# Will this change to a Trainium2 kernel pass its check?

The kernel runs 3 model parts in a row (bertl, mixerl, mpt1b) on the 8 cores of one Trainium2 chip. It is written with Tile and Bass and kept as a source tree under src/, which a build step joins into one file. The check builds it, runs it in the instruction-level simulator with the race detector on, and compares the outputs with a reference. The source before the change passes.

## The change

~~~diff
--- a/src/bertl/loads.py
+++ b/src/bertl/loads.py
@@ -9,7 +9,7 @@
     x = load_first(k)
     wq, wk, wv = (by_partition(k, f"w_{n}", w[f"bertl_w_{n}"]) for n in "qkv")
     issue(k, x[:2] + wq + x[2:4] + wk + x[4:] + wv)
-    k.keep("columns_a", Columns(k, "a", {n: w[f"bertl_{n}"] for n in ("b_q", "b_k", "b_v")}, nc.gpsimd))
+    k.keep("columns_a", Columns(k, "a", {n: w[f"bertl_{n}"] for n in ("b_q", "b_k", "b_v")}, nc.scalar))
     load_rest(k)
 def load_late(k):
     w, nc = k.ins, k.nc
--- a/src/bertl/norm_m.py
+++ b/src/bertl/norm_m.py
@@ -3,10 +3,11 @@
 from src.common.reduce import OwnerSum
 from src.common.weave import Done, Idle, Need, Step
 def finish(k, which, total, rows):
-    n2, y0 = k.buf(f"n2_{which}"), k.keep(f"y0_{which}", k.buf(f"y0_{which}"))
+    n2, every = k.buf(f"n2_{which}"), k.keep(f"y0_all_{which}", k.buf(f"y0_all_{which}"))
+    y0 = k.keep(f"y0_{which}", every[:rows, 0, :])
     v = total.value()
     mean, rstd = norm.stats(k, v, rows, EPS)
-    norm.affine(k, y0[:rows, :], v, mean, rstd, k["row_gm"][:rows, :], k["row_bm"][:rows, :], n2[:rows, :])
+    norm.affine(k, y0, v, mean, rstd, k["row_gm"][:rows, :], k["row_bm"][:rows, :], n2[:rows, :])
     return Step(v=4.2)
 def first(k):
     yield Need("x1c1")
--- a/src/bertl/plan.py
+++ b/src/bertl/plan.py
@@ -46,10 +46,8 @@
     "rcv_rest": Buf((128, 4, 1024), "norm", "mffn"),
     "n2_first": Buf((96, 1024), "norm", "norm", F32),
     "n2_rest": Buf((64, 1024), "chan", "mffn", F32),
-    "y0_first": Buf((96, 1024), "norm", "end"),
-    "y0_rest": Buf((64, 1024), "chan", "end"),
-    "y0_all_first": Buf((96, 8, 1024), "mffn", "end"),
-    "y0_all_rest": Buf((64, 8, 1024), "p.up", "end"),
+    "y0_all_first": Buf((96, 8, 1024), "norm", "end"),
+    "y0_all_rest": Buf((128, 4, 1024), "chan", "end"),
     "row_gm": Buf((128, 1024), "load", "mffn"),
     "row_bm": Buf((128, 1024), "load", "mffn"),
 }
--- a/src/common/banks.py
+++ b/src/common/banks.py
@@ -7,8 +7,8 @@
         self.pairs, self.singles, self.rest = pool("pairs", PAIRS), pool("singles", SINGLES), pool("rest", REST)
     def pair(self):
         return self.pairs.tile([128, 2, 512], F32, tag="pair", name="pair")
-    def single(self):
-        return self.singles.tile([128, 512], F32, tag="single", name="single")
+    def single(self, shape=(128, 512), dtype=F32):
+        return self.singles.tile(list(shape), dtype, tag="single", name="single")
     def misc(self, shape=(128, 512), dtype=F32):
         return self.rest.tile(list(shape), dtype, tag="misc", name="misc")
 
--- a/src/common/columns.py
+++ b/src/common/columns.py
@@ -12,7 +12,7 @@
         issue(k, loads, engine)
     def flip(self):
         k, n = self.k, self.at
-        ps = k.banks.misc((128, 1024), mybir.dt.bfloat16)
+        ps = k.banks.single((128, 1024), mybir.dt.bfloat16)
         k.nc.tensor.transpose(ps[:, :n], self.raw[:n, :], k.consts.eye[:n, :n])
         k.nc.vector.tensor_copy(out=self.cols[:, :n], in_=ps[:, :n])
 
--- a/src/common/exchange.py
+++ b/src/common/exchange.py
@@ -1,4 +1,7 @@
-from src.common.tokens import GROUP
+from concourse import mybir
+from src.common.routes import ARMS, engines_from, rank_of, route
+from src.common.tokens import CORES, GROUP
+POOL = mybir.EngineType.Pool
 def _send(k, dst, src, stream, last, **word):
     with k.tc.collective(replica_groups=GROUP, shared_outs=[dst], sems=2, stream=stream) as cc:
         arrived, read = cc.sems
@@ -9,4 +12,19 @@
     _send(k, dst, src, stream, last, rearrange=pattern, sizes=sizes or None)
 def to_all(k, dst, src, pattern="R p f -> S p R f", stream="main", last=False, **sizes):
     _send(k, dst, src, stream, last, repeat=pattern, sizes=sizes or None)
+def to_first(k, every, rows, stream, last=False):
+    b = every.shape[0] // rows
+    mine = every[:rows, 0, :]
+    with k.tc.collective(replica_groups=GROUP, shared_outs=[every], sems=2, stream=stream, alternate_barrier_sems=True) as cc:
+        arrived, read = cc.sems
+        for arm in k.tc.SwitchCoreId([POOL], n=ARMS):
+            r = rank_of(arm)
+            if r == 0:
+                cc.wait_entry_barrier(synchronizes=[every])
+                cc.wait_inc(arrived, sum(engines_from(arm, x) for x in range(1, CORES)), acquire=[every])
+                continue
+            pid, routing_id, mask = route(arm, 0)
+            there = every[r % b * rows : (r % b + 1) * rows, r // b, :]
+            cc.remote_dma(there, mine, remote_sem=arrived, pid=pid, routing_id=routing_id, dma_engine_mask=mask, local_sem=read)
+            cc.wait_inc(read, mask.bit_count(), acquire_for_writing=[mine], block_collective=last)
 
--- a/src/common/outputs.py
+++ b/src/common/outputs.py
@@ -1,12 +1,18 @@
-from src.common.exchange import to_all
+from concourse import mybir
+from src.common.exchange import to_first
+from src.common.routes import ARMS, rank_of
 from src.common.tokens import OWN, gathered_rows
-def gather(k, name, rows, stream="out", last=False):
-    every = k.buf(name)
-    to_all(k, every, rows, "R p c -> S p R c", stream=stream, last=last)
-    return every
-def store(k, every, views):
-    for n, dst in enumerate(views):
-        k.nc.sync.dma_start(out=dst, in_=every[n * OWN : (n + 1) * OWN, :, :])
+SP = mybir.EngineType.SP
+def send_out(k, every, views, stream="out", last=False):
+    rows = OWN * len(views)
+    b = every.shape[0] // rows
+    to_first(k, every, rows, stream, last)
+    for arm in k.tc.SwitchCoreId([SP], n=ARMS):
+        if rank_of(arm) == 0:
+            for n, dst in enumerate(views):
+                for x in range(b):
+                    at = x * rows + n * OWN
+                    k.nc.sync.dma_start(out=dst.rearrange("q (s b) d -> q b s d", b=b)[:, x, :, :], in_=every[at : at + OWN, :, :])
 def natural(out, tiles):
     return [gathered_rows(out, t) for t in tiles]
 
--- /dev/null
+++ b/src/common/routes.py
@@ -0,0 +1,13 @@
+from concourse.replica_groups import get_dma_mask_from_physical, logical_to_physical_core_id
+from src.common.tokens import CORES
+ARMS = 128
+def rank_of(arm):
+    return arm.logical % CORES
+def physical(arm, rank):
+    return logical_to_physical_core_id(arm.logical - rank_of(arm) + rank)
+def route(arm, rank):
+    to = physical(arm, rank)
+    return to % CORES, arm.pa.rid, get_dma_mask_from_physical(physical(arm, rank_of(arm)), to)
+def engines_from(arm, rank):
+    return get_dma_mask_from_physical(physical(arm, rank), physical(arm, rank_of(arm))).bit_count()
+
--- a/src/common/weave.py
+++ b/src/common/weave.py
@@ -39,7 +39,6 @@
             lane.need = op
         elif isinstance(op, Done):
             self.events[op.event] = max(self.now, lane.last) + op.lag
-            print('WEAVE', op.event, 'emit %.1f ready %.1f v %.1f s %.1f idle %.1f' % (self.now, self.events[op.event], self.clock['v'], self.clock['s'], self.idle))
         else:
             self.now += op.pe
             lane.last = self.now
--- a/src/mixerl/channel_ffn.py
+++ b/src/mixerl/channel_ffn.py
@@ -31,8 +31,9 @@
         if which == "crit":
             yield Need(f"m_{which}{t}")
         yield total.add_tile(lo // 16 + t, rcv[:, t, :])
-    y1 = k.keep(f"y1_{which}", k.buf(f"y1_{which}"))
-    k.nc.vector.tensor_tensor(out=y1[:hi, :], in0=total.value(), in1=k["x2"][:hi, :], op=mybir.AluOpType.add)
+    every = k.keep(f"y1_all_{which}", k.buf(f"y1_all_{which}"))
+    y1 = k.keep(f"y1_{which}", every[:hi, 0, :])
+    k.nc.vector.tensor_tensor(out=y1, in0=total.value(), in1=k["x2"][:hi, :], op=mybir.AluOpType.add)
     yield Step(v=1.3)
     yield Done(f"y1_{which}")
 
--- a/src/mixerl/plan.py
+++ b/src/mixerl/plan.py
@@ -31,9 +31,7 @@
     "hid2_rest": Buf((128, 4, 4, 128), Y, "p.up"),
     "part2_rest": Buf((128, 4, 1024), Y, "p.up"),
     "rcv2_rest": Buf((128, 4, 1024), Y, "p.up"),
-    "y1_crit": Buf((CRIT, 1024), Y, "end"),
-    "y1_rest": Buf((ROWS, 1024), Y, "end"),
-    "y1_all_crit": Buf((CRIT, 8, 1024), "p.up", "end"),
-    "y1_all_rest": Buf((ROWS - CRIT, 8, 1024), "p.up", "end"),
+    "y1_all_crit": Buf((128, 2, 1024), Y, "end"),
+    "y1_all_rest": Buf((ROWS, 8, 1024), "p.up", "end"),
 }
 
--- a/src/mpt1b/mlp.py
+++ b/src/mpt1b/mlp.py
@@ -1,7 +1,7 @@
 from concourse import mybir
 from src.common.exchange import to_owners
 from src.common.ffn import down_unit, up_unit
-from src.common.outputs import gather, store
+from src.common.outputs import send_out
 from src.common.reduce import OwnerSum
 from src.common.tokens import OWN
 from src.common.weave import Done, Need, Step
@@ -21,7 +21,8 @@
         to_owners(k, rcv[:, c, :, :], part[:, c, :, :], "R (S q) i c -> S (R q) i c", stream=f"rs{c}", last=True, q=16)
         yield Done(f"p{c}", 3.0)
 def finish(k):
-    y2 = k.buf("y2")
+    every = k.buf("y2_all")
+    y2 = every[:ROWS, 0, :]
     for c in range(2):
         yield Need(f"p{c}")
         total = OwnerSum(k, ROWS, 2)
@@ -31,5 +32,5 @@
         k.nc.vector.tensor_tensor(out=out, in0=total.value(), in1=k["y1_crit"][:ROWS, :], op=mybir.AluOpType.add)
         yield Step(v=1.3)
     rows = [k.outs[2][t * 128 : (t + 1) * 128, :].rearrange("(r q) d -> q r d", q=OWN) for t in range(2)]
-    store(k, gather(k, "y2_all", y2, last=True), rows)
+    send_out(k, every, rows, last=True)
 
--- a/src/mpt1b/plan.py
+++ b/src/mpt1b/plan.py
@@ -1,15 +1,14 @@
 from src.common.arena import Buf
 from src.mpt1b.config import ROWS
 BUFFERS = {
-    **{f"w_pup{n}": Buf((128, 4, 1024), "att", "p.up") for n in range(4)},
-    **{f"w_pdown{n}": Buf((128, 2, 2048), "att" if n < 1 else "ffn5", "p.down") for n in range(4)},
+    **{f"w_pup{n}": Buf((128, 4, 1024), "ffn", "p.up") for n in range(4)},
+    **{f"w_pdown{n}": Buf((128, 2, 2048), "ffn5" if n < 2 else "mffn", "p.down") for n in range(4)},
     "n3": Buf((ROWS, 1024), "mffn", "mffn"),
     "n3T": Buf((128, 16, ROWS), "mffn", "p.up"),
     "n3_all": Buf((128, 8, 16, ROWS), "mffn", "p.up"),
     "hid3T": Buf((128, 8, 2, 128), "p.up", "p.down"),
     "part3": Buf((128, 2, 2, 1024), "p.down", "end"),
     "rcv3": Buf((128, 2, 2, 1024), "p.down", "end"),
-    "y2": Buf((ROWS, 2048), "p.down", "end"),
-    "y2_all": Buf((ROWS, 8, 2048), "p.down", "end"),
+    "y2_all": Buf((128, 2, 2048), "p.down", "end"),
 }
 
--- a/src/schedule.py
+++ b/src/schedule.py
@@ -1,6 +1,6 @@
 from concourse import mybir
 from src.bertl import ffn as bffn, loads as bloads, norm_m, oproj, qkv, scores, softmax
-from src.common.outputs import gather, natural, store
+from src.common.outputs import natural, send_out
 from src.common.warm import warm
 from src.common.weave import Idle, Need, Weaver
 from src.mixerl import channel_ffn, channel_norm, fold, loads as mloads, token_mix, token_norm
@@ -21,22 +21,20 @@
     yield Idle("v")
     yield fold.fold(k)
 def late_loads(k):
-    yield Need("v1")
+    yield Need("x1_1")
     ploads.load_up(k, range(4))
-    ploads.load_down(k, range(1))
-    yield Need("x1_1")
-    ploads.load_down(k, range(1, 4))
-def send_out(k, name, rows, out, tiles, last=False):
-    store(k, gather(k, name, rows, last=last), natural(k.outs[out], tiles))
+    ploads.load_down(k, range(2))
+    yield Need("h2_rest")
+    ploads.load_down(k, range(2, 4))
 def outputs(k):
     yield Need("h2_rest")
-    send_out(k, "y0_all_first", k["y0_first"], 0, range(6))
+    send_out(k, k["y0_all_first"], natural(k.outs[0], range(6)))
     yield Need("n3")
     yield Need("y0_rest")
-    send_out(k, "y0_all_rest", k["y0_rest"], 0, range(6, 10))
-    send_out(k, "y1_all_crit", k["y1_crit"], 1, range(2))
+    send_out(k, k["y0_all_rest"], natural(k.outs[0], range(6, 10)))
+    send_out(k, k["y1_all_crit"], natural(k.outs[1], range(2)))
     yield Need("y1_rest")
-    send_out(k, "y1_all_rest", k["y1_rest"][32:, :], 1, range(2, 6), last=True)
+    send_out(k, k["y1_all_rest"][32:, :, :], natural(k.outs[1], range(2, 6)), last=True)
 def run(k):
     with k.tc.manual_schedule(engines=ENGINES):
         bloads.load_early(k)
~~~

## Review

The change moves outputs from an all-gather to a send to rank 0, merges y0, y1 and y2 into their gathered buffers and moves a bias load to the scalar queue. What do the lines of src/common/arena.py say?

~~~text
$ grep -rnE . src/common/arena.py
1:from dataclasses import dataclass
2:from concourse import mybir
3:BF16, F32 = mybir.dt.bfloat16, mybir.dt.float32
4:ALIGN = 32
5:LIMIT = 206 * 1024
6:@dataclass(frozen=True)
7:class Buf:
8:    shape: tuple
9:    first: str
10:    last: str
11:    dtype: object = BF16
12:    slots: int = 1
13:    @property
14:    def slot_bytes(self):
15:        n = 2 if self.dtype == BF16 else 4
16:        for d in self.shape[1:]:
17:            n *= d
18:        return -(-n // ALIGN) * ALIGN
19:def place(buffers, moments, limit=LIMIT):
20:    when = {m: i for i, m in enumerate(moments)}
21:    span = {n: (when[b.first], when[b.last]) for n, b in buffers.items()}
22:    size = {n: b.slot_bytes * b.slots for n, b in buffers.items()}
23:    placed = {}
24:    for n in sorted(buffers, key=lambda n: (-(span[n][1] - span[n][0]), -size[n], n)):
25:        a, z = span[n]
26:        assert a <= z, f"{n} ends before it begins"
27:        taken = sorted((o, o + size[m]) for m, o in placed.items() if span[m][0] <= z and a <= span[m][1])
28:        at = 0
29:        for lo, hi in taken:
30:            if at + size[n] <= lo:
31:                break
32:            at = max(at, hi)
33:        assert at + size[n] <= limit, f"no room for {n}: {size[n]} bytes at {at}"
34:        placed[n] = at
35:    return placed
36:class Arena:
37:    def __init__(self, k, buffers, moments):
38:        self.buffers, self.at = buffers, place(buffers, moments)
39:        self.pool = k.stack.enter_context(k.tc.sbuf_pool(name="arena", bufs=1))
40:        self.made = 0
(45 lines in all)
~~~

The arena gives disjoint bytes to buffers whose spans of named moments meet, at lines 19 to 35. What do the plan lines of src/bertl/plan.py give as lifetimes and shapes for the y0 buffers and their neighbours in memory?

~~~text
$ cat -n src/bertl/plan.py | sed -n '1,55p'
1	from src.bertl.config import HEAD, HEADS, SEG, SEG_OWN
2	from src.common.arena import F32, Buf
3	A, Z = "att", "oproj"
4	BUFFERS = {
5	    "x0": Buf((128, 5, 1024), "load", "proj"),
6	    "x1": Buf((128, 5, 1024), "load", "proj"),
7	    "xT": Buf((128, 8, 2 * SEG), "load", "proj"),
8	    "zeros": Buf((128, 512), "load", "proj"),
9	    "w_q": Buf((128, 8, 128), "load", "proj"),
10	    "w_k": Buf((128, 8, 128), "load", "proj"),
11	    "w_v": Buf((128, 8, 128), "load", "proj"),
12	    "rows_a": Buf((16, 128), "load", "proj"),
13	    "rows_b": Buf((96, 128), "load", "proj"),
14	    "cols_a": Buf((128, 16), "load", "end", F32),
15	    "cols_b": Buf((128, 96), "load", "end", F32),
16	    "b_q8": Buf((128, 1), "load", "proj", F32),
17	    "qT": Buf((128, SEG), "proj", Z, slots=2),
18	    "kT": Buf((128, SEG), "proj", Z, slots=2),
19	    "qA": Buf((HEAD + 1, HEADS, SEG), "proj", Z, slots=2),
20	    "kA": Buf((HEAD + 1, HEADS, SEG), "proj", Z, slots=2),
21	    "vA": Buf((128, 5, HEADS, HEAD + 1), "proj", Z, slots=2),
22	    "mx": Buf((128, 5, HEADS, 2), "proj", Z, F32, slots=2),
23	    "mx1": Buf((128, 5, HEADS), "proj", Z, F32, slots=2),
24	    "negm": Buf((128, 5, HEADS), "proj", Z, slots=2),
25	    "pT": Buf((128, 5, SEG), "proj", Z, slots=3),
26	    "rsum": Buf((128, HEADS), "proj", Z, F32, slots=4),
27	    "mix": Buf((128, 5, HEADS, HEAD), "proj", "ffn", slots=2),
28	    "mixR": Buf((SEG_OWN, 8, 128), "proj", "ffn", slots=2),
29	    "mixT": Buf((128, 8, SEG_OWN), A, "ffn", slots=2),
30	    "w_o": Buf((128, 8, 1024), "load", "ffn"),
31	    "x_own": Buf((SEG_OWN + 1, 1024), "load", "ffn", slots=2),
32	    "n1": Buf((SEG_OWN, 1024), A, "ffn", slots=2),
33	    "x1_tmp": Buf((128, 8, SEG_OWN), A, "ffn", F32, slots=2),
34	    "x1T": Buf((128, 8, SEG_OWN), A, "mffn", slots=2),
35	    "x1c": Buf((128, 8, 96), A, "norm"),
36	    "x1_all0": Buf((128, 8, 8, SEG_OWN), "att", "ffn"),
37	    "x1_all1": Buf((128, 8, 8, SEG_OWN), "att", "chan"),
38	    "w_up": Buf((128, 8, 512), "load", "chan"),
39	    "w_down": Buf((128, 4, 1024), "load", "chan"),
40	    "row_bd": Buf((1, 1024), "load", "mffn"),
41	    "hid_first": Buf((128, 4, 6, 128), "ffn", "ffn"),
42	    "part_first": Buf((128, 6, 1024), "ffn", "norm"),
43	    "rcv_first": Buf((128, 6, 1024), "ffn", "norm"),
44	    "hid_rest": Buf((128, 4, 4, 128), "norm", "chan"),
45	    "part_rest": Buf((128, 4, 1024), "norm", "chan"),
46	    "rcv_rest": Buf((128, 4, 1024), "norm", "mffn"),
47	    "n2_first": Buf((96, 1024), "norm", "norm", F32),
48	    "n2_rest": Buf((64, 1024), "chan", "mffn", F32),
49	    "y0_first": Buf((96, 1024), "norm", "end"),
50	    "y0_rest": Buf((64, 1024), "chan", "end"),
51	    "y0_all_first": Buf((96, 8, 1024), "mffn", "end"),
52	    "y0_all_rest": Buf((64, 8, 1024), "p.up", "end"),
53	    "row_gm": Buf((128, 1024), "load", "mffn"),
54	    "row_bm": Buf((128, 1024), "load", "mffn"),
55	}
~~~

The plan lists y0_first and y0_rest apart from the gathered buffers. Where in src/mixerl does each lane yield Need, Done or Idle, so that emission order around h2_rest can be traced?

~~~text
$ grep -rnE 'yield (Need|Done|Idle)|yield from|^def (lane|first|rest|finish|residual)' src/mixerl
src/mixerl/channel_ffn.py:8:def lane(k, which):
src/mixerl/channel_ffn.py:9:    yield Need(f"h2_{which}")
src/mixerl/channel_ffn.py:23:            yield Done(f"m_{which}{t}", 2.6 if which == "crit" else 5.0)
src/mixerl/channel_ffn.py:24:def finish(k, which):
src/mixerl/channel_ffn.py:27:    yield Need("x2")
src/mixerl/channel_ffn.py:28:    yield Need(f"m_{which}{0 if which == 'crit' else z - a - 1}")
src/mixerl/channel_ffn.py:32:            yield Need(f"m_{which}{t}")
src/mixerl/channel_ffn.py:37:    yield Done(f"y1_{which}")
src/mixerl/channel_norm.py:8:def lane(k):
src/mixerl/channel_norm.py:9:    yield Need("delta")
src/mixerl/channel_norm.py:20:    yield Done("h2_crit", 2.8)
src/mixerl/channel_norm.py:21:    yield Done("h2_rest", 5.5)
src/mixerl/channel_norm.py:22:def residual(k):
src/mixerl/channel_norm.py:23:    yield Need("h2_crit")
src/mixerl/channel_norm.py:24:    yield Idle("v")
src/mixerl/channel_norm.py:28:    yield Done("x2")
src/mixerl/token_norm.py:5:def lane(k):
src/mixerl/token_norm.py:11:    yield Done("hx", 2.6)
src/mixerl/token_mix.py:8:def lane(k):
src/mixerl/token_mix.py:9:    yield Need("hx")
src/mixerl/token_mix.py:27:    yield Done("delta", 3.0)
~~~

Placement arithmetic puts w_pdown2 on w_down and w_up, and w_pdown3 on x1_all1, all declared until chan; late_loads opens them at h2_rest. The weaver therefore decides. How many PE units and which Dones do bffn.lane_first and lane_rest carry?

~~~text
$ cat -n src/bertl/ffn.py | sed -n '1,47p'
1	from src.bertl.config import HIDDEN_TILES, K_STEPS
2	from src.common.exchange import to_owners
3	from src.common.ffn import down_unit, up_unit
4	from src.common.weave import Done, Need
5	TILES = {"first": 6, "rest": 4}
6	CHUNKS = {"first": ((0, 3), (3, 5), (5, 6)), "rest": ((0, 4),)}
7	def up(k, h, hid, x, j_view, n, tiles, owners):
8	    (a, z), (r0, nr) = tiles, owners
9	    out = hid[:, h, a:z, r0 * 16 : (r0 + nr) * 16].rearrange("p i (r q) -> p r i q", q=16)
10	    return up_unit(k, k["w_up"], h, n, j_view, K_STEPS, out, "p (r i q) -> p r i q", dict(r=nr, q=16), k["b_up"])
11	def buffers(k, which):
12	    hid, part, rcv = (k.keep(f"{n}_{which}", k.buf(f"{n}_{which}")) for n in ("hid", "part", "rcv"))
13	    return hid, part, rcv
14	def down(k, which, t, who):
15	    hid, part = k[f"hid_{which}"], k[f"part_{which}"]
16	    return down_unit(k, k["w_down"], lambda j: hid[:, j, t, :], HIDDEN_TILES, 0, part[:, t, :], who)
17	def send(k, which, n):
18	    a, z = CHUNKS[which][n]
19	    part, rcv = k[f"part_{which}"], k[f"rcv_{which}"]
20	    to_owners(k, rcv[:, a:z, :], part[:, a:z, :], "R (S q) i c -> S (R q) i c", stream=f"rs{n % 3}", q=16)
21	    return Done(f"b_{which}{n}", 2.5 + 0.7 * (z - a))
22	def lane_first(k):
23	    yield Need("x1_0")
24	    hid, _, _ = buffers(k, "first")
25	    x0 = k["x1_all0"]
26	    for h in range(HIDDEN_TILES):
27	        for g in range(2):
28	            yield up(k, h, hid, x0, lambda j: x0[:, 4 * g : 4 * g + 4, j, :], 320, (0, 5), (4 * g, 4))
29	    for n in range(2):
30	        for t in range(*CHUNKS["first"][n]):
31	            yield down(k, "first", t, "vs")
32	        yield send(k, "first", n)
33	    yield Need("x1_1")
34	    x1 = k["x1_all1"]
35	    for h in range(HIDDEN_TILES):
36	        yield up(k, h, hid, x1, lambda j: x1[:, :, j, 0:16], 128, (5, 6), (0, 8))
37	    yield down(k, "first", 5, "vs")
38	    yield send(k, "first", 2)
39	def lane_rest(k):
40	    yield Need("x1_1")
41	    hid, _, _ = buffers(k, "rest")
42	    x1 = k["x1_all1"]
43	    for h in range(HIDDEN_TILES):
44	        yield up(k, h, hid, x1, lambda j: x1[:, :, j, 16:80], 512, (0, 4), (0, 8))
45	    for t in range(4):
46	        yield down(k, "rest", t, "ss")
47	    yield send(k, "rest", 0)
~~~

lane_rest holds eight units ahead of h2_rest lags of 5.5, so it likely ends first; mlp.finish opens y2_all before its first Need, which by arena.py falls on w_pup0. How does the library treat a tile opened with an explicit offset over another, and when is a tile released?

~~~text
$ grep -rnE 'offset.*(overlap|alias|release)|overlap|def release|released|def tile\(|alternate_barrier_sems|def wait_entry_barrier|class SwitchCoreId|def SwitchCoreId|acquire_for_writing|block_collective' lib/concourse
(library or docs, not printed)
~~~

The grep points to bass.py line 1303 for the alternate set of barrier semaphores, to lines 111 and 220 of tile_rust.pyi for pools, and to open_sends.py line 656 about open sends. What does the documentation say on offsets of tiles, on wait_entry_barrier and on alternate_barrier_sems?

~~~text
$ grep -rnE 'offset=|alternate_barrier_sems|wait_entry_barrier|block_collective' docs
(library or docs, not printed)
~~~

The grep points to 02-tile.md lines 48 to 65, which let offset tiles overlap and base the wait on earlier written tiles. What counts as earlier there: the time the tile was opened, or the time of its first write, and what befalls a later use of an overlaid tile?

~~~text
$ cat -n docs/trainium-docs/programming-models/02-tile.md | sed -n '46,66p'
(library or docs, not printed)
~~~

By 02-tile.md line 48 the first write of a tile with an offset, not its opening, waits for the last use of tiles written earlier on its bytes, so y2_all opened early is likely harmless. Which lines of tile.py implement collective, wait_entry_barrier and a sender without a wait?

~~~text
$ grep -rnE 'alternate_barrier_sems|def (wait_entry_barrier|remote_dma|collective|SwitchCoreId|wait_inc|signal_entry\w*|_entry\w*)\b|(every|each) arm' lib/concourse/tile.py
(library or docs, not printed)
~~~

The grep points to lines of tile.py for collective and wait_entry_barrier. What do lines 2334 to 2412 demand of shared_outs, of cores that skip the entry wait, of one sender reusing the barrier for a second use, and of the sems?

~~~text
$ cat -n lib/concourse/tile.py | sed -n '2334,2412p'
(library or docs, not printed)
~~~

tile.py lines 2363 to 2367 ask for alternating sets where the transfers within a body leave some cores of a group untied to others. What do lines 1140 to 1219 of tile.py say of wait_entry_barrier, which cores must call it, and does a remote_dma without it on the sending core wait for the target?

~~~text
$ cat -n lib/concourse/tile.py | sed -n '1140,1219p'
(library or docs, not printed)
~~~

tile.py lines 1200 to 1206 say that a transfer which is a core's first operation in a basic block carries the entry wait itself, as each sender's is in to_first, so senders wait for rank 0. open_sends.py line 656 speaks of a blocking wait outside something, while to_first waits inside the SwitchCoreId arms; do lines 594 to 668 of open_sends.py refuse such a send?

~~~text
$ cat -n lib/concourse/open_sends.py | sed -n '594,668p'
(library or docs, not printed)
~~~

open_sends.py lines 649 to 658 refuse a reset of the descriptor rings that a send may still read, where the send counts on its own local_sem and some path lacks a GpSimd wait for its count. What do tile.py lines 727 to 806 say of wait_inc in control flow, of different counts in different arms and of acquire_for_writing and block_collective?

~~~text
$ cat -n lib/concourse/tile.py | sed -n '727,806p'
(library or docs, not printed)
~~~

On a slot that is not a kept semaphore, the wait_inc marker without block_collective itself executes nothing, and the lines read did not show whether Tile closes earlier sends before a branch. The other hazards look closed by placement and order; does the check accept the changed kernel?

## Verdict

1. The change merges own rows into column 0 of the gathered buffers, sends them to rank 0 in core-id arms, delays most of the mpt1b loads and moves a flip to a single bank.
2. Bytes: by arena.py lines 19 to 35, y2_all opens early on w_pup0, but 02-tile.md line 48 counts the first write.
3. w_pdown2 lands on w_down and w_up, w_pdown3 on x1_all1. Their bertl/ffn.py readers at lines 43 to 46 are eight units after x1_1, while h2_rest follows lags of 3.2, 2.6, 3.0 and 5.5; likely emitted earlier, not proven.
4. Entry: by tile.py lines 1200 to 1206 each sender's transfer, the first operation of its arm, carries the barrier wait, and rank 0 waits itself. Lines 756 to 761 allow different totals per arm and pad the join; alternating sets fit one-way bodies.
5. Weightiest risk, still open: open_sends.py lines 649 to 658 refuse a ring reset under a send whose own local_sem count GpSimd has not waited for on every path, and the non-last waits of to_first do not execute. No line read settles whether earlier sends are closed. Weighed as less likely than a pass.

Forecast: passes.

## The check

~~~text
tile_stack_bertl_mixerl_mpt1b.py: 45 modules, 1126 lines
Relative error of output 0 in the simulator: 3.813e-03
Relative error of output 1 in the simulator: 5.069e-03
Relative error of output 2 in the simulator: 5.780e-03
1 passed
~~~

## What the pass rests on

The changed kernel passed with relative errors up to 5.780e-03, though a pass does not show which guard carries it. tile.py lines 2363 to 2367 ask for alternating barrier sets when a body does not tie all cores together, as in to_first. With that argument taken out, does the check report a semaphore race on the barrier?

In to_first the seven senders transfer to rank 0 and hear nothing from one another, so the body does not tie every core to every other. alternate_barrier_sems=True gives successive sends on stream out two barrier sets in turn. Without it, a core past one entry barrier can signal the next on the same semaphore while another core still awaits the first, whose count could then be met by that later signal. The race detector should report a SemaphoreRace, likely between the sends of y0_all_rest and y1_all_crit, which follow each other in outputs.

~~~diff
--- a/src/common/exchange.py
+++ b/src/common/exchange.py
@@ -15,7 +15,7 @@
 def to_first(k, every, rows, stream, last=False):
     b = every.shape[0] // rows
     mine = every[:rows, 0, :]
-    with k.tc.collective(replica_groups=GROUP, shared_outs=[every], sems=2, stream=stream, alternate_barrier_sems=True) as cc:
+    with k.tc.collective(replica_groups=GROUP, shared_outs=[every], sems=2, stream=stream) as cc:
         arrived, read = cc.sems
         for arm in k.tc.SwitchCoreId([POOL], n=ARMS):
             r = rank_of(arm)
~~~

Semaphore race: the build goes through, and the simulator's race detector likely raises SemaphoreRace on a barrier semaphore of stream out, since a later entry signal can stand in for an earlier one.

~~~text
tile_stack_bertl_mixerl_mpt1b.py: 45 modules, 1126 lines
E   concourse.bass_interp.WorkerRaceCondition: Worker process crashed during simulation: 1 (exit code 1), 3 (exit code 1), 4 (exit code 1), 5 (exit code 1), 6 (exit code 1), 7 (exit code 1), 8 (exit code 1)
E   Worker 1 raised bass_rust.SemaphoreRace: core 6 (I-3176) increments semaphore 245:monotonic_245 from 48 to 50 and is ordered neither after Pool (I-2788)'s wait for it >= 48 nor after core 6 (I-2777) (incremented it to 34), core 4 (I-2777) (incremented it to 36), core 1 (I-2777) (incremented it to 38), core 7 (I-2777) (incremented it to 40), core 2 (I-2777) (incremented it to 42), core 3 (I-2777) (incremented it to 44), core 5 (I-2777) (incremented it to 46), core 0 (I-2777) (incremented it to 48), which that wait counted: on hardware it may land first and be what that wait saw instead.
E   (The other workers' errors are in this exception's `raised`, and on stderr.)
1 failed
~~~

## Why

In src/common/exchange.py, to_first sends from seven cores to rank 0, and the body carries nothing from one sender to another. With alternate_barrier_sems=True on its collective, the changed kernel passed. With that argument alone removed, the run ended in SemaphoreRace: core 6 raised monotonic_245 from 48 to 50, ordered neither after Pool's wait for 48 nor after the eight increments which that wait had counted. So a later signal could have been counted for an earlier one. The message names neither the stream nor the two sends, and the runs do not isolate the placements, the bank or the load order. In these runs, one-way sends to rank 0 failed without the argument and held with it, while the to_all sends of the source before the change held without it.

Read before the verdict: src/bertl/plan.py:1-55, src/bertl/ffn.py:1-47, docs/trainium-docs/programming-models/02-tile.md:46-66, lib/concourse/tile.py:2334-2412, lib/concourse/tile.py:1140-1219, lib/concourse/open_sends.py:594-668, lib/concourse/tile.py:727-806.
